# Will this change to a Trainium2 kernel pass its check?

The kernel runs 3 model parts in a row (internlm, longf, tinymoe) on the 8 cores of one Trainium2 chip. It is written with Tile and Bass and kept as a source tree under src/, which a build step joins into one file. The check builds it, runs it in the instruction-level simulator with the race detector on, and compares the outputs with a reference. The source before the change passes.

## The change

~~~diff
--- a/src/common/exchange.py
+++ b/src/common/exchange.py
@@ -3,6 +3,9 @@
 def send(g, to, out, in_, recv, sent):
     pid, rid, mask = to
     g.remote_dma(out, in_, recv, sent, pid, rid, mask)
+PROBE = {}
+def probe(g, arm):
+    signal(g, arm, 0, PROBE[rank(arm)], PROBE["sent"])
 def port(partition):
     return partition % 32 // 4 * 2 + partition // 64
 def dealt(moves, engines, turn, rows):
@@ -16,6 +19,7 @@
         first = turn * max(1, len({p for p, _ in mine}) // 4) % len(mine)
         yield [piece for _, piece in mine[first:] + mine[:first]]
 def send_all(g, arm, moves, recv, sent, own=ALL, rows=4):
+    probe(g, arm)
     transfers = []
     for close in (True, False):
         peers = [p for p in moves if near(arm, p) == close]
--- a/src/main.py
+++ b/src/main.py
@@ -1,7 +1,7 @@
 from contextlib import nullcontext
 from types import SimpleNamespace
 from src import schedule
-from src.common import arena, consts, stream
+from src.common import arena, consts, exchange, stream
 from src.common.types import BF
 from src.internlm import plan as internlm
 from src.longf import plan as longf
@@ -36,6 +36,8 @@
     sems = {n: tc.alloc_semaphore(n, fresh=True) for n in internlm.REMOTE + longf.REMOTE + tinymoe.REMOTE}
     sems |= {n: tc.alloc_semaphore(n) for n in internlm.LOCAL + longf.LOCAL + tinymoe.LOCAL + internlm.SENT + longf.SENT + tinymoe.SENT}
     sems |= {n: tc.alloc_semaphore(n) for n in schedule.SEMAPHORES}
+    exchange.PROBE.update({r: tc.alloc_semaphore(f"probe{r}", fresh=True) for r in range(8)})
+    exchange.PROBE["sent"] = tc.alloc_semaphore("probesent")
     k.s = SimpleNamespace(**sems)
     y1 = outs[1].rearrange("(r t) (h n) -> h t r n", t=64, h=2)
     stores = {"y0": [(outs[0][:], k.t.y0)], "y1": [(y1[h], k.t.y1[64 * h : 64 * h + 64]) for h in range(2)], "y2": [(outs[2][:], k.t.y2)]}
--- a/src/tinymoe/reduce.py
+++ b/src/tinymoe/reduce.py
@@ -1,3 +1,4 @@
+from src.common import exchange
 from src.common.exchange import send_all
 from src.common.matmul import accumulate
 from src.common.routes import CORES, EIGHT, IDS, NEAR, rank
@@ -11,6 +12,15 @@
     g, t, s = k.nc.gpsimd, k.t, k.s
     for n in range(GROUPS):
         for arm in g.switch_core_id(n=IDS):
+            if n == 0:
+                g.wait_ge(s.hs, 3)
+                exchange.probe(g, arm)
+                for e in range(5):
+                    g.wait_ge(s.mu, e + 1)
+                    exchange.probe(g, arm)
+                    if e > 2:
+                        k.stream.wait(g, f"piece{10+e}")
+                        exchange.probe(g, arm)
             g.wait_ge(s.pa if n % 2 else s.pd, n // 2 + 1)
             me, moves = rank(arm), {}
             for odd in (me % 2, 1 - me % 2):
@@ -30,6 +40,8 @@
 def finish_pool(k):
     g, t, s = k.nc.gpsimd, k.t, k.s
     for arm in g.switch_core_id(n=IDS):
+        g.wait_ge(s.x6r, SUM_IN)
+        exchange.probe(g, arm)
         g.wait_ge(s.su, 1)
         me = rank(arm)
         whole, half = SLICE * me + 64 * (me % 2), SLICE * me + 128 * (1 - me % 2)
@@ -42,6 +54,10 @@
             g.wait_ge(s.x7r, EIGHT * (CORES - 1))
         else:
             g.wait_ge(s.x7s, EIGHT)
+    for arm in g.switch_core_id(n=IDS):
+        g.wait_ge(exchange.PROBE["sent"], 26 if 0 < rank(arm) < 3 else 25)
+        for r in range(8 if rank(arm) == 0 else 0):
+            g.wait_ge(exchange.PROBE[r], 26 if 0 < r < 3 else 25)
         g.wait_ge(s.su, 2)
     g.clobber_nop([g.lower_ap(t.y2)])
     g.nop().then_inc(s.y2d, 1)
~~~

## Review

The diff adds probe signals, nine semaphores and new waits in the gpsimd stream. What surrounds the new waits in src/tinymoe/reduce.py, and which engines appear there?

~~~text
$ cat -n src/tinymoe/reduce.py | sed -n '1,80p'
1	from src.common.exchange import send_all
2	from src.common.matmul import accumulate
3	from src.common.routes import CORES, EIGHT, IDS, NEAR, rank
4	from src.tinymoe.config import GROUPS, ROWS_OUT, SLICE, SUM_IN, SUM_OUT, TOKENS
5	from src.tinymoe.down import group
6	def copy(k, g, engine):
7	    engine.wait_ge(k.s.yy, g + 1)
8	    dve = engine is k.nc.vector
9	    (engine.tensor_copy if dve else engine.copy)(k.t.part[:, 3 * g : 3 * g + 3].rearrange("p b t -> p (b t)"), group(k, g)).then_inc(k.s.pd if dve else k.s.pa, 1)
10	def scatter_pool(k):
11	    g, t, s = k.nc.gpsimd, k.t, k.s
12	    for n in range(GROUPS):
13	        for arm in g.switch_core_id(n=IDS):
14	            g.wait_ge(s.pa if n % 2 else s.pd, n // 2 + 1)
15	            me, moves = rank(arm), {}
16	            for odd in (me % 2, 1 - me % 2):
17	                whole, lo = 3 * n + 2 * odd, 64 * odd
18	                moves[2 * n + odd] = [(t.got[:, me], t.part[:, whole], 0), (t.goth[:, me], t.part[lo : lo + 64, 3 * n + 1], 0)]
19	            send_all(g, arm, moves, s.x6r, s.x6s, NEAR)
20	def sum_pe(k):
21	    pe, t, y = k.nc.tensor, k.t, k.bank[5][0:TOKENS, 0:SLICE]
22	    pe.wait_ge(k.s.sl, 4)
23	    pe.wait_ge(k.s.x6r, SUM_IN)
24	    accumulate(pe, y[:, 0:128], ((t.got[:, r], t.ident) for r in range(CORES)))
25	    accumulate(pe, y[:, 128:SLICE], ((t.goth[:, r], t.ident[0:64, 0:64]) for r in range(CORES)), new=False).then_inc(k.s.sm, 1)
26	def sum_dve(k):
27	    k.nc.vector.wait_ge(k.s.sm, 1)
28	    k.nc.vector.tensor_copy(k.t.tb, k.bank[5][0:TOKENS, 0:SLICE]).then_inc(k.s.su, 1)
29	    k.nc.vector.tensor_copy(k.t.y2[:, 0:SLICE], k.bank[5][0:TOKENS, 0:SLICE]).then_inc(k.s.su, 1)
30	def finish_pool(k):
31	    g, t, s = k.nc.gpsimd, k.t, k.s
32	    for arm in g.switch_core_id(n=IDS):
33	        g.wait_ge(s.su, 1)
34	        me = rank(arm)
35	        whole, half = SLICE * me + 64 * (me % 2), SLICE * me + 128 * (1 - me % 2)
36	        if me:
37	            send_all(g, arm, {0: [(t.y2[:, whole : whole + 128], t.tb[:, 0:128], 0), (t.y2[:, half : half + 64], t.tb[:, 128:SLICE], 0)]}, s.x7r, s.x7s, NEAR)
38	    for arm in g.switch_core_id(n=IDS):
39	        if rank(arm) < 3:
40	            g.wait_ge(s.x5s, ROWS_OUT)
41	        if rank(arm) == 0:
42	            g.wait_ge(s.x7r, EIGHT * (CORES - 1))
43	        else:
44	            g.wait_ge(s.x7s, EIGHT)
45	        g.wait_ge(s.su, 2)
46	    g.clobber_nop([g.lower_ap(t.y2)])
47	    g.nop().then_inc(s.y2d, 1)
48	    g.wait_ge(s.x6s, SUM_OUT)
~~~

The new waits stand on nc.gpsimd. Where does src call send_all, signal, send or a remote operation, so that the 25 and 26 can be counted per rank?

~~~text
$ grep -rnE 'send_all|signal|remote_|\bsend\(|exchange' src
src/tinymoe/reduce.py:1:from src.common.exchange import send_all
src/tinymoe/reduce.py:19:            send_all(g, arm, moves, s.x6r, s.x6s, NEAR)
src/tinymoe/reduce.py:37:            send_all(g, arm, {0: [(t.y2[:, whole : whole + 128], t.tb[:, 0:128], 0), (t.y2[:, half : half + 64], t.tb[:, 128:SLICE], 0)]}, s.x7r, s.x7s, NEAR)
src/tinymoe/enter.py:3:from src.common.exchange import send_all
src/tinymoe/enter.py:48:            send_all(g, arm, {peer: [(t.hx[:, rank(arm)], t.hown, 0)] for peer in order(rank(arm))}, s.x5r, s.x5s, NEAR)
src/internlm/deliver.py:1:from src.common.exchange import send
src/internlm/deliver.py:31:            send(g, to_any(arm, 0), t.y0[128 * tile_of(me) : 128 * tile_of(me) + 128, lo : lo + n], t.yn[:, at : at + n], s.y0r, s.y0s)
src/internlm/deliver.py:32:            send(g, to_any(arm, 0), t.y0[first : first + FIRST, lo : lo + n], t.yn0[:, at : at + n], s.y0r, s.y0s)
src/internlm/gather.py:1:from src.common.exchange import send_all
src/internlm/gather.py:10:        send_all(g, arm, {peer: [(to, t.mine[:, i], 0)] for peer in order(me) if i == tile_of(peer)}, s.x1r1, s.x1s)
src/internlm/gather.py:17:        send_all(g, arm, {peer: [(to, mine[:, tile_of(peer) - 1], 0)] for peer in order(me)}, s.x1r0, s.x1s0, NEAR, 8)
src/common/routes.py:23:def for_signal(arm, peer):
src/common/exchange.py:2:from src.common.routes import ALL, for_signal, near, rank, route, shares
src/common/exchange.py:3:def send(g, to, out, in_, recv, sent):
src/common/exchange.py:5:    g.remote_dma(out, in_, recv, sent, pid, rid, mask)
src/common/exchange.py:18:def send_all(g, arm, moves, recv, sent, own=ALL, rows=4):
src/common/exchange.py:27:    g.remote_dma_fused(transfers, local_sem=sent)
src/common/exchange.py:28:def signal(g, arm, peer, recv, sent):
src/common/exchange.py:29:    pid, rid, mask = for_signal(arm, peer)
src/common/exchange.py:30:    g.remote_sem_update(recv, sent, pid, rid, mask)
src/longf/parts.py:1:from src.common.exchange import send_all
src/longf/parts.py:20:        send_all(g, arm, moves, s.x4b, s.x4bs)
src/longf/handover.py:1:from src.common.exchange import send_all
src/longf/handover.py:11:        send_all(g, arm, {peer: [(t.lx[:, l, me % 2], t.yT[:, 0:3], 0)] for peer in order(me)[::2]}, getattr(s, f"x2r{l}"), s.x2s, NEAR)
src/longf/handover.py:19:        send_all(g, arm, {me ^ 4: inner}, s.x2h, s.x2hs)
src/longf/mlp.py:1:from src.common.exchange import send_all
src/longf/mlp.py:23:        send_all(g, arm, {peer: [own] for peer in order(me)[::2]}, s.x4r, s.x4s)
src/longf/finish.py:2:from src.common.exchange import send, signal
src/longf/finish.py:12:            signal(g, arm, peer, s.y1c, s.y1cs)
src/longf/finish.py:29:        send(g, to_any(arm, 0), k.t.y1[:, rank(arm)], k.t.y1b, k.s.y1r, k.s.y1s)
src/longf/scatter.py:1:from src.common.exchange import send_all
src/longf/scatter.py:12:        send_all(g, arm, moves, s.x3r, s.x3s)
~~~

The grep listed every send_all: reduce 19 and 37, enter 48, gather 10 and 17, parts 20, handover 11 and 19, mlp 23, scatter 12. In which sections and engine order do the programs run?

~~~text
$ grep -rnE . src/schedule.py
1:from src.order import attention, experts, longf, mlp
2:SECTIONS = (
3:    ("attention", attention.PROGRAMS, "go1", {}, ()),
4:    ("longf", longf.PROGRAMS, "go2", {}, ()),
5:    ("mlp", mlp.PROGRAMS, "go3", {}, ()),
6:    ("experts", experts.PROGRAMS, "go4", {"y2": "y2d"}, ()),
7:    ("arrival", experts.ARRIVAL, None, {"y0": "y0d"}, ("y0",)),
8:    ("last", experts.LAST, None, {"y1": "y1d"}, ("y1", "y2")),
9:)
10:SEMAPHORES = ("go1", "go2", "go3", "go4", "y0d", "y1d", "y2d")
~~~

The diff adds new waits on hs, mu and x6r in the gpsimd stream. How are hs, mu, x6r and pd incremented, and by whom, and what else uses the semaphores?

~~~text
$ grep -rnE 's\.(hs|mu|x6r|pd|pa|yy|su|sl|sm)\b|"(hs|mu)"' src
src/tinymoe/down.py:28:            last.then_inc(s.yy, 1)
src/tinymoe/experts.py:9:        pe.wait_ge(s.hs, SOURCES)
src/tinymoe/experts.py:13:        pe.wait_ge(s.sl if kind == "gate" else s.hd, e - 1)
src/tinymoe/experts.py:22:    last.then_inc(s.mg if kind == "gate" else s.mu, 1)
src/tinymoe/experts.py:28:    a.activation(k.t.sg[:, e % 2].rearrange("p f t -> p (f t)"), rows(k, "gate", e), ACT.Silu).then_inc(s.sl, 1)
src/tinymoe/experts.py:31:    dve.wait_ge(s.sl, e + 1)
src/tinymoe/experts.py:37:    dve.wait_ge(s.mu, e + 1)
src/tinymoe/reduce.py:7:    engine.wait_ge(k.s.yy, g + 1)
src/tinymoe/reduce.py:9:    (engine.tensor_copy if dve else engine.copy)(k.t.part[:, 3 * g : 3 * g + 3].rearrange("p b t -> p (b t)"), group(k, g)).then_inc(k.s.pd if dve else k.s.pa, 1)
src/tinymoe/reduce.py:14:            g.wait_ge(s.pa if n % 2 else s.pd, n // 2 + 1)
src/tinymoe/reduce.py:19:            send_all(g, arm, moves, s.x6r, s.x6s, NEAR)
src/tinymoe/reduce.py:22:    pe.wait_ge(k.s.sl, 4)
src/tinymoe/reduce.py:23:    pe.wait_ge(k.s.x6r, SUM_IN)
src/tinymoe/reduce.py:25:    accumulate(pe, y[:, 128:SLICE], ((t.goth[:, r], t.ident[0:64, 0:64]) for r in range(CORES)), new=False).then_inc(k.s.sm, 1)
src/tinymoe/reduce.py:27:    k.nc.vector.wait_ge(k.s.sm, 1)
src/tinymoe/reduce.py:28:    k.nc.vector.tensor_copy(k.t.tb, k.bank[5][0:TOKENS, 0:SLICE]).then_inc(k.s.su, 1)
src/tinymoe/reduce.py:29:    k.nc.vector.tensor_copy(k.t.y2[:, 0:SLICE], k.bank[5][0:TOKENS, 0:SLICE]).then_inc(k.s.su, 1)
src/tinymoe/reduce.py:33:        g.wait_ge(s.su, 1)
src/tinymoe/reduce.py:45:        g.wait_ge(s.su, 2)
src/tinymoe/plan.py:30:    return [(s.mg, 1), (s.mu, 1), (s.mg, 2), (s.mu, 2), (s.dw, 1)][j - 10 : j - 9]
src/tinymoe/enter.py:64:        dve.tensor_tensor(t.h[:, r], rows, t.gm.unsqueeze(2).to_broadcast([128, CHUNKS, ROWS]), ALU.mult).then_inc(k.s.hs, 1)
~~~

mu is incremented at experts.py 22. How many experts, increments and readers does src/tinymoe/experts.py define?

~~~text
$ cat -n src/tinymoe/experts.py | sed -n '1,50p'
1	from src.common.types import ACT, ALU
2	from src.tinymoe.config import BLOCKS, CHUNKS, PIECES, SOURCES, TOKENS
3	BANK = {"gate": (3, 5), "up": (4, 6)}
4	def rows(k, kind, e):
5	    return k.bank[BANK[kind][e % 2]][:, 0 : BLOCKS * TOKENS]
6	def pe(k, kind, e):
7	    pe, t, s, j = k.nc.tensor, k.t, k.s, PIECES.index((kind, e))
8	    if j == 0:
9	        pe.wait_ge(s.hs, SOURCES)
10	        pe.wait_ge(s.ge, 3)
11	        pe.wait_ge(s.nv, 2)
12	    if e >= 2:
13	        pe.wait_ge(s.sl if kind == "gate" else s.hd, e - 1)
14	    w, acc = getattr(t, f"piece{j}"), rows(k, kind, e)
15	    parts = len(k.stream.numbers[f"piece{j}"])
16	    for n in range(parts):
17	        k.stream.wait_part(pe, f"piece{j}", n)
18	        for f in range(BLOCKS):
19	            for c in range(CHUNKS // parts * n, CHUNKS // parts * (n + 1)):
20	                y = acc[:, TOKENS * f : TOKENS * f + TOKENS]
21	                last = pe.matmul(y, w[:, c, 128 * f : 128 * f + 128], t.h[:, :, c], start=f == c == 0, stop=c == CHUNKS - 1, skip_group_check=True)
22	    last.then_inc(s.mg if kind == "gate" else s.mu, 1)
23	def silu_act(k, e):
24	    a, s = k.nc.scalar, k.s
25	    if e >= 2:
26	        a.wait_ge(s.hd, e - 1)
27	    a.wait_ge(s.mg, e + 1)
28	    a.activation(k.t.sg[:, e % 2].rearrange("p f t -> p (f t)"), rows(k, "gate", e), ACT.Silu).then_inc(s.sl, 1)
29	def hidden_dve(k, e):
30	    dve, t, s = k.nc.vector, k.t, k.s
31	    dve.wait_ge(s.sl, e + 1)
32	    gate = t.gb[:, e].unsqueeze(1).to_broadcast([128, BLOCKS, TOKENS])
33	    dve.tensor_tensor(t.sg[:, e % 2], t.sg[:, e % 2], gate, ALU.mult).then_inc(s.sb, 1)
34	    if e >= 2:
35	        dve.wait_ge(s.dw, e - 1)
36	    dve.wait_ge(s.sb, e + 1)
37	    dve.wait_ge(s.mu, e + 1)
38	    up = rows(k, "up", e).rearrange("p (f t) -> p f t", f=BLOCKS)
39	    dve.tensor_tensor(t.hid3[:, e % 2], t.sg[:, e % 2], up, ALU.mult).then_inc(s.hd, 1)
~~~

The grep put a guard list for j from 10 with mg, mu and dw at plan.py 30. Which loads and pieces does src/tinymoe/plan.py book, with which guards and which remote semaphores?

~~~text
$ cat -n src/tinymoe/plan.py | sed -n '1,60p'
1	from src.common.arena import R1, R2, R4, SLOTS
2	from src.common.stream import SHORT
3	from src.common.types import BF, F32
4	from src.internlm.config import TILES
5	from src.tinymoe.config import CHUNKS, PIECES
6	PLACES = {
7	    "h": (R1 + 41600, (128, 3, 12, 32), BF), "y2": (R2 + 28288, (96, 1536), BF), "part": (R2 + 3712, (128, 12, 96), BF),
8	    "sg": (R2 + 19072, (128, 2, 4, 96), F32), "hid3": (R2 + 12928, (128, 2, 4, 96), BF),
9	    "got": (R4, (128, 8, 96), BF), "goth": (R4 + 1536, (64, 8, 96), BF), "gm": (R4 + 6400, (128, 12), BF), "gt": (R4 + 6432, (96, 5), BF),
10	    "gtf": (R4 + 6464, (96, 5), F32), "gb": (R4 + 6496, (128, 5, 96), F32), "xn": (R4 + 8416, (128, 384), BF), "hown": (R4 + 9184, (64, 12, 32), BF), "hx": (R1 + 14464, (64, 3, 12, 32), BF),
11	    "tb": (R4 + 9952, (96, 192), BF), "diag": (R2 + 3712, (96, 5, 96), BF),
12	    **{f"piece{j}": (SLOTS[j % len(SLOTS)], (128, 4, 1536) if kind == "down" else (128, 12, 512), BF) for j, (kind, _) in enumerate(PIECES)},
13	}
14	LOCAL = "gp gq rq xs hp hw hr hs mg mu sl sb hd dw yy pd pa sm su".split()
15	REMOTE = ["x5r", "x6r", "x7r"]
16	SENT = ["x5s", "x6s", "x7s"]
17	EARLY = 8
18	def room(k, j):
19	    s = k.s
20	    if j == 0:
21	        return [(s.tx, 6), (s.sq, 9)]
22	    if j < 3:
23	        return [(s.tx, 2 * TILES), (s.sq, 3 * TILES), (s.acc, TILES)]
24	    if j == 3:
25	        return [(s.pv, 10)]
26	    if j < 7:
27	        return [(s.oo, 3)]
28	    if j < 10:
29	        return [(s.lo, 1), (s.up, 3), (s.dn, 2)][: j - 6]
30	    return [(s.mg, 1), (s.mu, 1), (s.mg, 2), (s.mu, 2), (s.dw, 1)][j - 10 : j - 9]
31	def load_small(k):
32	    k.stream.load("gates", (k.t.gt, k.ins["tinymoe_gates"][:]))
33	    k.stream.load("gm", (k.t.gm, k.ins["tinymoe_g_m"].rearrange("(p c) -> p c", c=CHUNKS)))
34	def load_pieces(k, lo, hi):
35	    for j in range(lo, hi):
36	        kind, e = PIECES[j]
37	        dst, src = getattr(k.t, f"piece{j}"), k.ins["tinymoe_w_" + kind][e]
38	        if kind == "down":
39	            src, step = src.rearrange("(f p) n -> p f n", p=128), 1
40	        else:
41	            src, step = src.rearrange("(p c) n -> p c n", c=CHUNKS), 2 if j < EARLY else 4
42	        for sem, value in room(k, j):
43	            k.nc.sync.wait_ge(sem, value)
44	        k.stream.load(f"piece{j}", *((dst[:, c : c + step], src[:, c : c + step]) for c in range(0, dst.shape[1], step)), cut=SHORT // 2 if j == 0 else SHORT if j < EARLY else None)
~~~

The grep put the hs increment on dve at enter.py 64 and a send_all at enter.py 48. Which ranks send there, how often does hs rise, and what does gpsimd do before?

~~~text
$ cat -n src/tinymoe/enter.py | sed -n '1,75p'
1	from src.common import root
2	from src.common.consts import REP
3	from src.common.exchange import send_all
4	from src.common.routes import IDS, NEAR, order, rank
5	from src.common.types import ACT, ALU
6	from src.tinymoe.config import CHUNKS, HALF, ROWS, ROWS_IN, ROWS_OUT, SOURCES
7	def owners(engine):
8	    for arm in engine.switch_core_id(n=IDS):
9	        if rank(arm) < SOURCES:
10	            yield arm
11	def squares_act(k):
12	    k.nc.scalar.wait_ge(k.s.yb, 1)
13	    k.nc.scalar.activation(k.t.xn, k.t.y1b, ACT.Square, accum_out=k.t.ln[:, 4:5]).then_inc(k.s.rq, 1)
14	def pair_pe(k):
15	    k.nc.tensor.wait_ge(k.s.rq, 1)
16	    k.nc.tensor.wait_ge(k.s.yb, 1)
17	    k.nc.tensor.matmul(k.bank[4][:, 388:389], k.t.pair, k.t.ln[:, 4:5], start=True, stop=True).then_inc(k.s.rq, 1)
18	def rms_act(k):
19	    t, rq = k.t, k.s.rq
20	    k.nc.scalar.wait_ge(rq, 2)
21	    root.act(k, rq, 2, k.bank[4][:, 388:389], t.ln[:, 5:6], t.ln[:, 6:7], 1.0 / HALF, t.eps6)
22	def scale_dve(k):
23	    k.nc.vector.wait_ge(k.s.rq, 4)
24	    k.nc.vector.tensor_scalar(k.t.xn, k.t.y1b, k.t.ln[:, 6:7], None, ALU.mult).then_inc(k.s.xs, 1)
25	def pick_pe(k):
26	    pe, t = k.nc.tensor, k.t
27	    pe.wait_ge(k.s.dd, 1)
28	    pe.wait_ge(k.s.xs, 1)
29	    columns = t.xn.rearrange("r (q c) -> r c q", c=CHUNKS)
30	    for c in range(CHUNKS):
31	        for h in range(2):
32	            out = k.bank[7][32 * h : 32 * h + 32, ROWS * c : ROWS * c + ROWS]
33	            last = pe.matmul(out, columns[:, c], t.pick[:, ROWS * h : ROWS * h + ROWS], start=True, stop=True, skip_group_check=True)
34	    last.then_inc(k.s.hp, 1)
35	    pe.wait_ge(k.s.hw, 1)
36	def picked_dve(k):
37	    k.nc.vector.wait_ge(k.s.hp, 1)
38	    k.nc.vector.tensor_copy(k.t.hown.rearrange("p c t -> p (c t)"), k.bank[7][0:64, 0 : ROWS * CHUNKS]).then_inc(k.s.hw, 1)
39	def sent_sp(k):
40	    for arm in k.nc.sync.switch_core_id(n=IDS):
41	        if rank(arm) < SOURCES:
42	            k.nc.sync.wait_ge(k.s.x5s, ROWS_OUT)
43	def pool(k):
44	    g, t, s = k.nc.gpsimd, k.t, k.s
45	    for arm in g.switch_core_id(n=IDS):
46	        if rank(arm) < SOURCES:
47	            g.wait_ge(s.hw, 1)
48	            send_all(g, arm, {peer: [(t.hx[:, rank(arm)], t.hown, 0)] for peer in order(rank(arm))}, s.x5r, s.x5s, NEAR)
49	def spread_pe(k):
50	    pe, t, s = k.nc.tensor, k.t, k.s
51	    pe.wait_ge(s.con, REP)
52	    pe.wait_ge(s.ge, 3)
53	    pe.wait_ge(s.dd, 1)
54	    pe.wait_ge(s.nv, 2)
55	    pe.wait_ge(s.x5r, ROWS_IN)
56	    for r in range(SOURCES):
57	        pe.matmul(k.bank[5 + r][:, 0 : ROWS * CHUNKS], t.rep[0:64, :], t.hx[:, r], start=True, stop=True).then_inc(s.hr, 1)
58	def gain_dve(k):
59	    dve, t = k.nc.vector, k.t
60	    k.stream.wait(dve, "gm")
61	    for r in range(SOURCES):
62	        dve.wait_ge(k.s.hr, r + 1)
63	        rows = k.bank[5 + r][:, 0 : ROWS * CHUNKS].rearrange("p (c t) -> p c t", c=CHUNKS)
64	        dve.tensor_tensor(t.h[:, r], rows, t.gm.unsqueeze(2).to_broadcast([128, CHUNKS, ROWS]), ALU.mult).then_inc(k.s.hs, 1)
~~~

The schedule showed six sections, with experts, arrival and last taken from src/order. In which order do the programs stand there?

~~~text
$ grep -rnE . src/order
src/order/experts.py:1:from src.common import warm
src/order/experts.py:2:from src.internlm import deliver
src/order/experts.py:3:from src.longf import finish
src/order/experts.py:4:from src.tinymoe import down, enter, experts, plan, reduce
src/order/experts.py:5:def sp(k):
src/order/experts.py:6:    plan.load_pieces(k, 8, 15)
src/order/experts.py:7:def pe(k):
src/order/experts.py:8:    enter.spread_pe(k)
src/order/experts.py:9:    warm.pe(k, 5, 2)
src/order/experts.py:10:    for e in range(5):
src/order/experts.py:11:        experts.pe(k, "gate", e)
src/order/experts.py:12:        experts.pe(k, "up", e)
src/order/experts.py:13:        if e:
src/order/experts.py:14:            down.pe(k, e - 1)
src/order/experts.py:15:    down.pe(k, 4)
src/order/experts.py:16:    warm.pe(k, 12, 3)
src/order/experts.py:17:    reduce.sum_pe(k)
src/order/experts.py:18:def act(k):
src/order/experts.py:19:    k.nc.scalar.preload_act_table_set("silu_and_others")
src/order/experts.py:20:    for e in range(5):
src/order/experts.py:21:        experts.silu_act(k, e)
src/order/experts.py:22:    for g in (1, 3):
src/order/experts.py:23:        reduce.copy(k, g, k.nc.scalar)
src/order/experts.py:24:def dve(k):
src/order/experts.py:25:    enter.gain_dve(k)
src/order/experts.py:26:    for e in range(5):
src/order/experts.py:27:        experts.hidden_dve(k, e)
src/order/experts.py:28:    for g in (0, 2):
src/order/experts.py:29:        reduce.copy(k, g, k.nc.vector)
src/order/experts.py:30:    reduce.sum_dve(k)
src/order/experts.py:31:def pool(k):
src/order/experts.py:32:    finish.ready_pool(k)
src/order/experts.py:33:    finish.pool(k)
src/order/experts.py:34:    reduce.scatter_pool(k)
src/order/experts.py:35:    reduce.finish_pool(k)
src/order/experts.py:36:PROGRAMS = (sp, pool, pe, act, dve)
src/order/experts.py:37:ARRIVAL, LAST = (deliver.arrived_sp,), (finish.arrived_sp,)
src/order/longf.py:1:from src.common import warm
src/order/longf.py:2:from src.internlm import gather
src/order/longf.py:3:from src.internlm import output as first
(320 lines in all)
~~~

Order lines 5 to 36 put the piece loads on sp before pool, so piece13 and piece14 are booked. Room lines 30 feed them from mu and dw of PE. The reduce read used GROUPS, SLICE, SUM_IN and SUM_OUT from src/tinymoe/config.py. What values do these constants and SOURCES have?

~~~text
$ grep -rnE . src/tinymoe/config.py
1:WIDTH, FEATURES, TOKENS = 1536, 512, 96
2:EXPERTS = 5
3:CHUNKS = 12
4:BLOCKS = 4
5:SOURCES, ROWS = 3, 32
6:HALF = 384
7:SLICE = 192
8:GROUPS = 4
9:ROWS_IN, ROWS_OUT = SOURCES * 2, 8 * 2
10:SUM_IN = SUM_OUT = 8 * 4
11:PIECES = [("gate", 0), ("up", 0), ("gate", 1), ("up", 1), ("down", 0), ("gate", 2), ("up", 2), ("down", 1),
12:          ("gate", 3), ("up", 3), ("down", 2), ("gate", 4), ("up", 4), ("down", 3), ("down", 4)]
~~~

Config gave SOURCES 3, SUM_IN 32 and EXPERTS 5. The first grep put signal with y1c at finish.py 12 before the experts sends. How are signals there counted, waited for, and repeated per rank?

~~~text
$ cat -n src/longf/finish.py | sed -n '1,50p'
1	from src.common import layernorm
2	from src.common.exchange import send, signal
3	from src.common.routes import CORES, EIGHT, IDS, order, rank, to_any
4	from src.longf.config import HALO, MIX_OUT, PART_OUT, X1_OUT
5	from src.tinymoe.config import SUM_OUT
6	def ready_pool(k):
7	    g, s = k.nc.gpsimd, k.s
8	    g.wait_ge(s.x4s, X1_OUT)
9	    g.wait_ge(s.x4bs, PART_OUT)
10	    for arm in g.switch_core_id(n=IDS):
11	        for peer in order(0) if rank(arm) == 0 else ():
12	            signal(g, arm, peer, s.y1c, s.y1cs)
13	def pe(k):
14	    layernorm.pair_pe(k, 1)
15	def dve(k):
16	    dve, t, s = k.nc.vector, k.t, k.s
17	    dve.wait_ge(s.zz, 3)
18	    layernorm.stats_dve(k, 1, t.x1)
19	    layernorm.spread_dve(k, 1)
20	    layernorm.centre_dve(k, t.x1, t.vec[:, 2])
21	    layernorm.scale_dve(k, 1, 2, t.y1b, t.vec[:, 3]).then_inc(s.yb, 1)
22	def act(k):
23	    layernorm.deviation_act(k, 1)
24	def pool(k):
25	    g = k.nc.gpsimd
26	    for arm in g.switch_core_id(n=IDS):
27	        g.wait_ge(k.s.yb, 1)
28	        g.wait_ge(k.s.y1c, 1)
29	        send(g, to_any(arm, 0), k.t.y1[:, rank(arm)], k.t.y1b, k.s.y1r, k.s.y1s)
30	def arrived_sp(k):
31	    sp, s = k.nc.sync, k.s
32	    sp.wait_ge(s.x2hs, HALO)
33	    sp.wait_ge(s.x3s, MIX_OUT)
34	    sp.wait_ge(s.y1s, EIGHT)
35	    for arm in sp.switch_core_id(n=IDS):
36	        if rank(arm) == 0:
37	            sp.wait_ge(s.y1cs, CORES)
38	            sp.wait_ge(s.y1r, EIGHT * CORES)
39	            sp.wait_ge(s.x6s, SUM_OUT)
40	    sp.clobber_nop([sp.lower_ap(k.t.y1)])
41	    sp.nop().then_inc(s.y1d, 1)
~~~

Finish lines 12 and 37 show one sent increment per signal. How many times do the order files call the pool functions with sends, and with which arguments?

~~~text
$ grep -rnE '(gather|first|handover|scatter|parts|mlp|finish|enter|deliver|reduce)\.\w*pool|\.pool\(|for .* in range|def pool' src/order
src/order/experts.py:10:    for e in range(5):
src/order/experts.py:20:    for e in range(5):
src/order/experts.py:26:    for e in range(5):
src/order/experts.py:31:def pool(k):
src/order/experts.py:32:    finish.ready_pool(k)
src/order/experts.py:33:    finish.pool(k)
src/order/experts.py:34:    reduce.scatter_pool(k)
src/order/experts.py:35:    reduce.finish_pool(k)
src/order/longf.py:17:    for n in range(2):
src/order/longf.py:40:    for n in range(2):
src/order/longf.py:46:    for n in range(2):
src/order/longf.py:51:def pool(k):
src/order/longf.py:52:    handover.sent_pool(k)
src/order/longf.py:53:    handover.halo_pool(k)
src/order/longf.py:54:    gather.first_pool(k)
src/order/longf.py:55:    scatter.pool(k)
src/order/mlp.py:26:    for q in range(3):
src/order/mlp.py:28:    for tile in range(2):
src/order/mlp.py:29:        for q in range(3):
src/order/mlp.py:43:    for q in range(3):
src/order/mlp.py:65:def pool(k):
src/order/mlp.py:66:    mlp.share_pool(k)
src/order/mlp.py:67:    parts.pool(k, 0)
src/order/mlp.py:68:    parts.pool(k, 1)
src/order/mlp.py:69:    deliver.pool(k, range(3, 8))
src/order/mlp.py:70:    enter.pool(k)
src/order/mlp.py:71:    deliver.pool(k, range(3))
src/order/attention.py:27:    for i in range(2, 5):
src/order/attention.py:64:    for b in range(3):
src/order/attention.py:73:    for i in range(2, 5):
src/order/attention.py:96:    for i in range(2):
src/order/attention.py:97:        for b in range(2):
src/order/attention.py:102:    for i in range(2, 5):
src/order/attention.py:138:def pool(k):
src/order/attention.py:139:    consts.pool(k)
src/order/attention.py:140:    for half in range(2):
src/order/attention.py:142:    for half in range(2):
src/order/attention.py:144:    for half in range(2):
src/order/attention.py:146:    gather.pool(k, 1)
src/order/attention.py:147:    for half in range(2):
(45 lines in all)
~~~

Longf order 51 to 55 and mlp order 65 to 71 give halo, first gather, scatter, share, parts twice and enter. How many sends does src/order/attention.py have in its pool program?

~~~text
$ cat -n src/order/attention.py | sed -n '136,170p'
136	    attend.mixed_dve(k, 9)
137	    output.dve(k, 0)
138	def pool(k):
139	    consts.pool(k)
140	    for half in range(2):
141	        project.sums(k, 0, half, k.nc.gpsimd)
142	    for half in range(2):
143	        project.sums(k, 1, half, k.nc.gpsimd)
144	    for half in range(2):
145	        project.sums(k, 2, half, k.nc.gpsimd)
146	    gather.pool(k, 1)
147	    for half in range(2):
148	        project.sums(k, 3, half, k.nc.gpsimd)
149	    project.sums(k, 4, 0, k.nc.gpsimd)
150	    gather.pool(k, 2)
151	    gather.pool(k, 3)
152	    gather.pool(k, 4)
153	    handover.pool(k)
154	    gather.sent_pool(k)
155	PROGRAMS = (consts.act, sp, pool, pe, act, dve)
~~~

Attention 146 to 153 gave four gathers and one handover per rank. The semaphore id budget stays open. The counts, waits and engine orders that were read close, except that the send_all lines of gather, handover, scatter, mlp and parts were seen without their loops. Does the changed kernel pass the check?

## Verdict

1. The change puts a signal to rank 0 before each send_all, adds gpsimd waits and probes in scatter_pool and finish_pool, and takes nine semaphores. No tile is placed or written anew, and no old wait is removed.
2. Final counts. attention 146 to 153 gives four gathers and one handover; longf 53 to 55 gives halo, first gather and scatter; mlp 66 to 68 gives one share and two parts: 5 + 3 + 3 = 11. Four scatter groups make 15. enter 46 adds one for ranks 0 to 2, reduce 36 one for ranks above 0. Explicit probes: 1 + 5 + 2 + 1 = 9. Totals are 25, 26 for ranks 1 and 2, and 25. Finish 12 and 37 show one sent count per signal. The waits match; the send_all lines of gather, handover, scatter, mlp and parts were seen without their loops.
3. Deadlock. hs rises three times (enter 61 to 64), mu five times on PE (experts 22). In the experts section PE waits for gpsimd's sends in spread_pe, before the experts (x5r, enter 55), and in sum_pe, after all of them (x6r, reduce 23); the x5r sends (enter 48) stand in the earlier mlp section. piece13 and piece14 are loaded by sync after mu 2 and dw 1 (plan 30). The x6r wait in finish_pool stands after each rank's four scatter sends. No cycle appears.
4. Semaphore race. Each probe id has one source and a full-count wait before y2d. piece13 and piece14 are the last loads.
5. Self-signalling by rank 0 exists at finish 11.
6. Open, and weighing most: the id budget for the nine new semaphores, whose value was not printed. It likely holds.

Forecast: passes.

## The check

~~~text
tile_stack_internlm_longf_tinymoe.py: 44 modules, 1627 lines
Relative error of output 0 in the simulator: 3.439e-03
Relative error of output 1 in the simulator: 5.694e-03
Relative error of output 2 in the simulator: 6.913e-03
1 passed
~~~

## What the pass rests on

The kernel passed, so the id budget held. The final waits on PROBE ids precede the context's clear, which tile_rust.pyi 734 to 747 describes. Which library lines say what the race detector reports for a clear with remote increments still pending?

~~~text
$ grep -rnE 'SemaphoreRace|clear.{0,100}(in flight|pending|unordered|remote|race)|(remote|increment).{0,80}after.{0,30}clear' lib/concourse
(library or docs, not printed)
~~~

The probes rest on the end waits in reduce.py. What lines do the changed sources hold for PROBE, so that one wait alone can be taken away?

~~~text
$ grep -rnE 'PROBE|probe' src
src/tinymoe/reduce.py:17:                exchange.probe(g, arm)
src/tinymoe/reduce.py:20:                    exchange.probe(g, arm)
src/tinymoe/reduce.py:23:                        exchange.probe(g, arm)
src/tinymoe/reduce.py:44:        exchange.probe(g, arm)
src/tinymoe/reduce.py:58:        g.wait_ge(exchange.PROBE["sent"], 26 if 0 < rank(arm) < 3 else 25)
src/tinymoe/reduce.py:60:            g.wait_ge(exchange.PROBE[r], 26 if 0 < r < 3 else 25)
src/main.py:39:    exchange.PROBE.update({r: tc.alloc_semaphore(f"probe{r}", fresh=True) for r in range(8)})
src/main.py:40:    exchange.PROBE["sent"] = tc.alloc_semaphore("probesent")
src/common/exchange.py:6:PROBE = {}
src/common/exchange.py:7:def probe(g, arm):
src/common/exchange.py:8:    signal(g, arm, 0, PROBE[rank(arm)], PROBE["sent"])
src/common/exchange.py:22:    probe(g, arm)
~~~

The grep showed reduce.py 60 as the one line that waits on PROBE of a rank, while exchange.py 8 increments these ids on rank 0. The library search showed that SemaphoreRace is a RaceCondition and that one kernel drains sends before cleanup. Does the detector object once lines 59 and 60 are gone?

On rank 0, reduce.py 59 and 60 wait until every probe id has received its full 25 or 26 increments before y2d is raised and the context can clear the ids. Each id has its own source rank, and line 60 is the one wait on these ids in src. Without it, nothing on rank 0 observes the increments of the other ranks, so the clear at the context's close is not ordered after them. The run should then end with SemaphoreRace, likely naming a probe id and the clear.

~~~diff
--- a/src/tinymoe/reduce.py
+++ b/src/tinymoe/reduce.py
@@ -56,8 +56,6 @@
             g.wait_ge(s.x7s, EIGHT)
     for arm in g.switch_core_id(n=IDS):
         g.wait_ge(exchange.PROBE["sent"], 26 if 0 < rank(arm) < 3 else 25)
-        for r in range(8 if rank(arm) == 0 else 0):
-            g.wait_ge(exchange.PROBE[r], 26 if 0 < r < 3 else 25)
         g.wait_ge(s.su, 2)
     g.clobber_nop([g.lower_ap(t.y2)])
     g.nop().then_inc(s.y2d, 1)
~~~

The build succeeds and the simulator stops with SemaphoreRace on core 0: the clear of a probe id at the close is not ordered with remote increments. The outputs are likely not compared.

~~~text
tile_stack_internlm_longf_tinymoe.py: 44 modules, 1625 lines
E   concourse.bass_interp.WorkerRaceCondition: Worker process crashed during simulation: 1 (exit code 1)
E   Worker 1 raised bass_rust.SemaphoreRace: Pool (I-28136) clears semaphore 215:probe0 from 25 to 0 but is not ordered after these increments of it, which may then land after it:
E     core 0 (I-5583) (incremented it to 1)
E     core 0 (I-6106) (incremented it to 2)
E     core 0 (I-6620) (incremented it to 3)
E     core 0 (I-7134) (incremented it to 4)
E     core 0 (I-7648) (incremented it to 5)
E     core 0 (I-9158) (incremented it to 6)
E     core 0 (I-10167) (incremented it to 7)
E     core 0 (I-10681) (incremented it to 8)
E     core 0 (I-11803) (incremented it to 9)
E     core 0 (I-12317) (incremented it to 10)
E     core 0 (I-12831) (incremented it to 11)
E     core 0 (I-13863) (incremented it to 12)
E     core 0 (I-20345) (incremented it to 13)
E     core 0 (I-20347) (incremented it to 14)
E     core 0 (I-20349) (incremented it to 15)
E     core 0 (I-20351) (incremented it to 16)
E     core 0 (I-20353) (incremented it to 17)
E     core 0 (I-20358) (incremented it to 18)
E     core 0 (I-20360) (incremented it to 19)
E     core 0 (I-20365) (incremented it to 20)
E     core 0 (I-20367) (incremented it to 21)
E     core 0 (I-23587) (incremented it to 22)
E     core 0 (I-24101) (incremented it to 23)
E     core 0 (I-24615) (incremented it to 24)
E     core 0 (I-25137) (incremented it to 25)
1 failed
~~~

## Why

On rank 0, the loop at lines 59 and 60 of src/tinymoe/reduce.py waits for the full count of each of the eight probe semaphores, 26 for ranks 1 and 2 and 25 for the others, before y2d is raised. With it the kernel passed. With only those two lines removed, worker 1 (core 0) raised SemaphoreRace: Pool clears probe0 from 25 to 0, not ordered after 25 increments, each listed under core 0. The wait for 25 on probesent was still there, so it did not order that clear. The report names only probe0, so these runs do not isolate the other seven waits, nor the added waits on hs, mu, piece13, piece14 and x6r. To carry away: the probe signals passed with rank 0's full-count waits; without them probe0's clear was refused, although its value had reached 25.

Read before the verdict: src/tinymoe/reduce.py:1-80, src/tinymoe/experts.py:1-50, src/tinymoe/plan.py:1-60, src/tinymoe/enter.py:1-75, src/longf/finish.py:1-50, src/order/attention.py:136-170.
